# Will this change to a Trainium2 kernel pass its check?

The kernel runs 3 model parts in a row (internlm, longf, tinymoe) on the 8 cores of one Trainium2 chip. It is written with Tile and Bass and kept as a source tree under src/, which a build step joins into one file. The check builds it, runs it in the instruction-level simulator with the race detector on, and compares the outputs with a reference. The source before the change passes.

## The change

~~~diff
--- a/src/longf/plan.py
+++ b/src/longf/plan.py
@@ -1,8 +1,9 @@
 from src.common import stream
 from src.common.arena import C, R1, R2
+from src.common.routes import SIXTEEN
 from src.common.types import BF, F32
 from src.internlm.config import LOADS as BEFORE
-from src.longf.config import BIG_DOWN, BIG_O, BIG_UP, HALF, LOAD_QKV
+from src.longf.config import BIG_DOWN, BIG_O, BIG_UP, HALF, HEADS, LOAD_QKV
 PLACES = {
     "q": (R2, (128, 2, 256), BF), "kk": (R2 + 1024, (128, 2, 384), BF), "vv": (R2 + 2560, (128, 3, 192), BF),
     "lx": (R2 + 3712, (128, 2, 2, 3, 128), BF), "lown": (R2 + 8320, (128, 2, 3, 64), BF), "lmix": (R2 + 9088, (64, 3, 256), BF),
@@ -43,5 +44,5 @@
 def load_up(k):
     load_big(k, BIG_UP, k.t.wu, "w_up", [(k.s.lk, 2), (k.s.lq, 2)])
 def load_down(k):
-    load_big(k, BIG_DOWN, k.t.wd, "w_down", [(k.s.lo, 1)])
+    load_big(k, BIG_DOWN, k.t.wd, "w_down", [(k.s.x3s, SIXTEEN * 4 * HEADS)])
 
--- a/src/schedule.py
+++ b/src/schedule.py
@@ -53,6 +53,7 @@
     attend.mix_pe(k, 7)
     attend.turn_pe(k, 8)
     attend.turn_pe(k, 9)
+    warm.pe(k, 3, 3)
     attend.mix_pe(k, 8)
     attend.mix_pe(k, 9)
     output.begin_pe(k, 0)
@@ -77,9 +78,9 @@
         attend.turned_act(k, u)
         attend.turned_act(k, u + 1)
     attend.exp_act(k, 6)
+    heads.act(k, 4)
+    project.value_act(k, 4)
     attend.exp_act(k, 7)
-    project.value_act(k, 4)
-    heads.act(k, 4)
     attend.turned_act(k, 6)
     attend.turned_act(k, 7)
     attend.exp_act(k, 8)
@@ -217,7 +218,7 @@
     scatter.pool(k)
 def mlp_sp(k):
     lplan.load_down(k)
-    mplan.load_pieces(k, 2, 5)
+    mplan.load_pieces(k, 2, 7)
     enter.sent_sp(k)
 def mlp_pe(k):
     gates.pe(k)
@@ -275,7 +276,7 @@
     parts.pool(k, 1)
     enter.pool(k)
 def experts_sp(k):
-    mplan.load_pieces(k, 5, 15)
+    mplan.load_pieces(k, 7, 15)
 def experts_pe(k):
     for e in range(5):
         experts.pe(k, "gate", e)
--- a/src/tinymoe/plan.py
+++ b/src/tinymoe/plan.py
@@ -1,7 +1,9 @@
 from src.common import stream
 from src.common.arena import R1, R2, R4, SLOTS
+from src.common.routes import SIXTEEN
 from src.common.types import BF, F32
 from src.internlm.config import TILES
+from src.longf.config import HEADS, MATES
 from src.tinymoe.config import BIG_PIECES, CHUNKS, LOAD_GATES, PIECES, WIDTH
 PLACES = {
     "h": (R1 + 41600, (128, 3, 12, 32), BF), "y2": (R2 + 28288, (96, 1536), BF), "part": (R2 + 3712, (96, 1536), F32),
@@ -14,19 +16,21 @@
 LOCAL = "gp gq rq xs hp hw mg mu sl sb hd dw yy pd pa su".split()
 REMOTE = ["x5r", "x6r", "x7r"]
 SENT = ["x5s", "x6s", "x7s"]
-EARLY = 5
+EARLY = 7
 def room(k, j):
     s = k.s
     if j == 0:
         return [(s.tx, 2 * TILES), (s.sq, 3 * TILES), (s.acc, TILES)]
     if j == 1:
         return [(s.lk, 2), (s.lq, 2)]
-    if j < 4:
-        return [(s.oo, 3), (s.up, 1)]
-    if j == 4:
-        return [(s.zz, 1)]
+    if j == 2:
+        return [(s.x3s, SIXTEEN * 4 * HEADS)]
+    if j < 5:
+        return [(s.oo, 3), (s.x4s, SIXTEEN * MATES)]
+    if j < 7:
+        return [(s.lo, 1), (s.up, 3), (s.dn, 2), (s.x4s, SIXTEEN * 3 * MATES)]
     if j < 9:
-        return [(s.oo, 3), (s.lo, 1), (s.up, 3), (s.dn, 2)]
+        return []
     return [(s.mg, 1), (s.mu, 1), (s.mg, 2), (s.mu, 2), (s.dw, 1), (s.mg, 3)][j - 9 : j - 8]
 def load_small(k):
     stream.small(k.nc, k.ring, LOAD_GATES, [(k.t.gt, k.ins["tinymoe_gates"][:]), (k.t.gm, k.ins["tinymoe_g_m"].rearrange("(p c) -> p c", c=CHUNKS))])
~~~

## Review

The diff rewrites room() and EARLY in src/tinymoe/plan.py and swaps the guard of load_down to x3s. This read of the whole file asks where PLACES puts the big pieces, how room's pairs become waits, and how load_pieces uses EARLY.

~~~text
$ cat -n src/tinymoe/plan.py | sed -n '1,75p'
1	from src.common import stream
2	from src.common.arena import R1, R2, R4, SLOTS
3	from src.common.types import BF, F32
4	from src.internlm.config import TILES
5	from src.tinymoe.config import BIG_PIECES, CHUNKS, LOAD_GATES, PIECES, WIDTH
6	PLACES = {
7	    "h": (R1 + 41600, (128, 3, 12, 32), BF), "y2": (R2 + 28288, (96, 1536), BF), "part": (R2 + 3712, (96, 1536), F32),
8	    "sg": (R2 + 19072, (128, 2, 4, 96), F32), "hid3": (R2 + 12928, (128, 2, 4, 96), BF), "s1": (R2 + 35200, (96, 4, 192), F32),
9	    "got": (R4, (96, 8, 192), F32), "gm": (R4 + 6400, (128, 12), BF), "gt": (R4 + 6432, (96, 5), BF),
10	    "gtf": (R4 + 6464, (96, 5), F32), "gb": (R4 + 6496, (128, 5, 96), F32), "xn": (R4 + 8416, (128, 384), BF), "hown": (R4 + 9184, (128, 12, 32), BF),
11	    "tb": (R4 + 9952, (96, 192), BF), "diag": (R2 + 3712, (96, 5, 96), BF),
12	    **{f"piece{j}": (SLOTS[j % len(SLOTS)], (128, 4, 1536) if kind == "down" else (128, 12, 512), BF) for j, (kind, _) in enumerate(PIECES)},
13	}
14	LOCAL = "gp gq rq xs hp hw mg mu sl sb hd dw yy pd pa su".split()
15	REMOTE = ["x5r", "x6r", "x7r"]
16	SENT = ["x5s", "x6s", "x7s"]
17	EARLY = 5
18	def room(k, j):
19	    s = k.s
20	    if j == 0:
21	        return [(s.tx, 2 * TILES), (s.sq, 3 * TILES), (s.acc, TILES)]
22	    if j == 1:
23	        return [(s.lk, 2), (s.lq, 2)]
24	    if j < 4:
25	        return [(s.oo, 3), (s.up, 1)]
26	    if j == 4:
27	        return [(s.zz, 1)]
28	    if j < 9:
29	        return [(s.oo, 3), (s.lo, 1), (s.up, 3), (s.dn, 2)]
30	    return [(s.mg, 1), (s.mu, 1), (s.mg, 2), (s.mu, 2), (s.dw, 1), (s.mg, 3)][j - 9 : j - 8]
31	def load_small(k):
32	    stream.small(k.nc, k.ring, LOAD_GATES, [(k.t.gt, k.ins["tinymoe_gates"][:]), (k.t.gm, k.ins["tinymoe_g_m"].rearrange("(p c) -> p c", c=CHUNKS))])
33	def load_pieces(k, lo, hi):
34	    for j in range(lo, hi):
35	        kind, e = PIECES[j]
36	        dst, src = getattr(k.t, f"piece{j}"), k.ins["tinymoe_w_" + kind][e]
37	        if kind == "down":
38	            src = src.rearrange("(f p) n -> p f n", p=128)
39	            if j < EARLY:
40	                parts = [(dst[:, :, lo : lo + 512], src[:, :, lo : lo + 512]) for lo in range(0, WIDTH, 512)]
41	            else:
42	                parts = [(dst[:, f], src[:, f]) for f in (slice(0, 2), slice(2, 3), slice(3, 4))]
43	        else:
44	            src = src.rearrange("(p c) n -> p c n", c=CHUNKS)
45	            of = lambda ap, c: ap.rearrange("p (a b) n -> p b a n", b=3)[:, c] if j < EARLY else ap[:, 4 * c : 4 * c + 4]
46	            parts = [(of(dst, c), of(src, c)) for c in range(3)]
47	        stream.large(k.nc, k.big, BIG_PIECES[j], [(parts, room(k, j))])
~~~

Pieces lie in SLOTS[j % len(SLOTS)] and each is sent by stream.large on k.big with room(k, j) as waits; the first lines do not show how waits are issued or what SLOTS holds. Following the names SLOTS, EARLY, BIG_PIECES and SIXTEEN: where are they set and used across src?

~~~text
$ grep -rnE 'SLOTS|EARLY|BIG_|PIECES|^SIXTEEN|^MATES|^HEADS|R[124]\b.*=|^HALF|def large|^TILES|^R[0-9C]' src
src/tinymoe/down.py:2:from src.tinymoe.config import BIG_PIECES, BLOCKS, EXPERTS, HALF, PIECES, TOKENS
src/tinymoe/down.py:5:    pe, t, s, j = k.nc.tensor, k.t, k.s, PIECES.index(("down", e))
src/tinymoe/down.py:6:    pe.wait_ge(k.big[BIG_PIECES[j] % BIG], 16 * PARTS * (BIG_PIECES[j] // BIG + 1))
src/tinymoe/experts.py:4:from src.tinymoe.config import BIG_PIECES, BLOCKS, CHUNKS, PIECES, SOURCES, TOKENS
src/tinymoe/experts.py:9:    pe, t, s, j = k.nc.tensor, k.t, k.s, PIECES.index((kind, e))
src/tinymoe/experts.py:16:    pe.wait_ge(k.big[BIG_PIECES[j] % BIG], 16 * PARTS * (BIG_PIECES[j] // BIG + 1))
src/tinymoe/config.py:8:HALF = 384
src/tinymoe/config.py:11:PIECES = [("gate", 0), ("up", 0), ("gate", 1), ("up", 1), ("down", 0), ("gate", 2), ("up", 2), ("down", 1),
src/tinymoe/config.py:13:BIG_PIECES = (5, 7, *range(9, 22))
src/tinymoe/plan.py:2:from src.common.arena import R1, R2, R4, SLOTS
src/tinymoe/plan.py:5:from src.tinymoe.config import BIG_PIECES, CHUNKS, LOAD_GATES, PIECES, WIDTH
src/tinymoe/plan.py:12:    **{f"piece{j}": (SLOTS[j % len(SLOTS)], (128, 4, 1536) if kind == "down" else (128, 12, 512), BF) for j, (kind, _) in enumerate(PIECES)},
src/tinymoe/plan.py:17:EARLY = 5
src/tinymoe/plan.py:35:        kind, e = PIECES[j]
src/tinymoe/plan.py:39:            if j < EARLY:
src/tinymoe/plan.py:45:            of = lambda ap, c: ap.rearrange("p (a b) n -> p b a n", b=3)[:, c] if j < EARLY else ap[:, 4 * c : 4 * c + 4]
src/tinymoe/plan.py:47:        stream.large(k.nc, k.big, BIG_PIECES[j], [(parts, room(k, j))])
src/internlm/config.py:2:TILES = 5
src/internlm/config.py:18:BIG_O = (0, 1, 2, 3)
src/internlm/output.py:3:from src.internlm.config import BIG_O, CHUNKS, FIRST, GROUP, LOAD_XO, OWN, STEPS, TILES, UNITS, block
src/internlm/output.py:12:        for j in BIG_O:
src/internlm/plan.py:5:from src.internlm.config import BIG_O, CHUNKS, FIRST, LOAD_XO, TILES, columns_of, tile_of
src/internlm/plan.py:40:        for j in BIG_O:
src/common/arena.py:3:R1 = CONST + 2880
src/common/arena.py:4:R2 = R1 + 43904
src/common/arena.py:5:R4 = R2 + 41504
src/common/arena.py:11:SLOTS = [zone + n * PIECE for zone in (A, B, C) for n in range(3)]
src/common/stream.py:9:def large(nc, big, first, loads):
src/longf/config.py:5:MATES = 4
src/longf/config.py:6:HALF = 384
src/longf/config.py:15:BIG_O, BIG_UP, BIG_DOWN = 4, 6, 8
src/longf/output.py:5:from src.longf.config import BIG_O, CHUNKS, FIRST_UNIT, HALF, HEADS, LOAD_BO, LOAD_VEC, OWNERS, UNITS
src/longf/output.py:9:    pe.wait_ge(k.big[BIG_O % BIG], 16 * PARTS * (BIG_O // BIG + 1))
src/longf/mlp.py:5:from src.longf.config import BIG_DOWN, BIG_UP, CHUNKS, FIRST_UNIT, HALF, HIDDEN, LOAD_BDOWN, LOAD_BUP, MATES, UNITS
src/longf/mlp.py:28:        pe.wait_ge(k.big[BIG_UP % BIG], 16 * PARTS * (BIG_UP // BIG + 1))
src/longf/mlp.py:55:            pe.wait_ge(k.big[BIG_DOWN % BIG], 16 * PARTS * (BIG_DOWN // BIG + 1))
src/longf/plan.py:5:from src.longf.config import BIG_DOWN, BIG_O, BIG_UP, HALF, LOAD_QKV
src/longf/plan.py:42:    load_big(k, BIG_O, k.t.wo2, "w_o", [])
src/longf/plan.py:44:    load_big(k, BIG_UP, k.t.wu, "w_up", [(k.s.lk, 2), (k.s.lq, 2)])
src/longf/plan.py:46:    load_big(k, BIG_DOWN, k.t.wd, "w_down", [(k.s.lo, 1)])
~~~

Line 11 of src/common/arena.py builds nine SLOTS from zones A, B and C, and stream.large is at src/common/stream.py:9; the zone addresses and the body of large were not shown, nor was SIXTEEN. Following those names: what do the lines of src/common say of zone addresses?

~~~text
$ grep -rnE . src/common/arena.py
1:from src.common.types import BF, F32
2:CONST = 16512
3:R1 = CONST + 2880
4:R2 = R1 + 43904
5:R4 = R2 + 41504
6:A = R4 + 10336
7:PIECE = 12288
8:B = A + 3 * PIECE
9:C = B + 37888
10:assert C + 3 * PIECE <= 229344
11:SLOTS = [zone + n * PIECE for zone in (A, B, C) for n in range(3)]
12:BANKS = {
13:    0: "x transposed (chunks 0..7); internlm output, blocks 0..2; scores of longf unit 12; longf output and down; expert sum",
14:    1: "x transposed (chunks 8..15); q/k transposed of tiles 3, 4; weights of unit 9; scores of longf unit 13; internlm output, blocks 3..7; longf down; expert sum",
15:    2: "q/k/v, even tiles; scores of unit 9; longf k of tile 1; weights of odd longf units; longf up; y0 turned back; expert sum",
16:    3: "q/k/v, odd tiles; scores of unit 9; longf q/v of tile 1; mix of odd longf units; longf up; y0 of tile 0 turned back; gate, even",
17:    4: "q/k transposed of tiles 0..2, weights of a unit transposed; x1 transposed; norms; up, even",
18:    5: "scores, even units (unit 8 takes 5 and 6); longf k of tile 0; longf up; gate, odd",
19:    6: "scores, odd units; longf q/v of tile 0; longf down; up, odd",
20:    7: "mix of a unit; gates of the expert layer; longf down; selected rows",
21:}
22:class Places:
23:    def __init__(self, tensors):
24:        self.tensors, self.used = tensors, set()
25:    def __getattr__(self, name):
26:        self.used.add(name)
27:        return self.tensors[name]
28:def place(nc, places):
29:    return Places({n: nc.alloc_sbuf_tensor_at(n, list(shape), dtype, offset=at)[:] for n, (at, shape, dtype) in places.items()})
30:def banks(nc):
31:    every = nc.alloc_psum_tensor("banks", [128, 8, 512], F32)
32:    return [every[:, b] for b in range(8)], [every[:, b].bitcast(BF) for b in range(8)], every[:]
~~~

The grep put stream.large at src/common/stream.py:9, the function that load_pieces calls with room(k, j). This read asks which engine issues the waits and the transfers, which semaphore each part increments, and whether an empty room list leaves any guard.

~~~text
$ cat -n src/common/stream.py | sed -n '1,30p'
1	RING, BIG, PARTS = 16, 4, 3
2	def semaphores(tc):
3	    return [tc.alloc_semaphore(f"ring{n}") for n in range(RING)], [tc.alloc_semaphore(f"big{n}") for n in range(BIG)]
4	def small(nc, ring, first, loads):
5	    for j, (dst, src) in enumerate(loads, first):
6	        if j >= RING:
7	            nc.sync.wait_ge(ring[j % RING], 16 * (j // RING))
8	        nc.sync.dma_start(dst, src).then_inc(ring[j % RING], 16)
9	def large(nc, big, first, loads):
10	    for j, (parts, credits) in enumerate(loads, first):
11	        assert len(parts) == PARTS
12	        if j >= BIG:
13	            nc.sync.wait_ge(big[j % BIG], 16 * PARTS * (j // BIG))
14	        for sem, value in credits:
15	            nc.sync.wait_ge(sem, value)
16	        for dst, src in parts:
17	            nc.sync.dma_start(dst, src).then_inc(big[j % BIG], 16)
~~~

Lines 13, 15 and 17 of src/common/stream.py run on nc.sync: a slot wait on big, the credits, then three transfers of 16 each. SLOTS 0-2 start at A, 3-5 at B, 6-8 at C. The changed file src/longf/plan.py comes next: which longf tiles lie in those zones?

~~~text
$ cat -n src/longf/plan.py | sed -n '1,48p'
1	from src.common import stream
2	from src.common.arena import C, R1, R2
3	from src.common.types import BF, F32
4	from src.internlm.config import LOADS as BEFORE
5	from src.longf.config import BIG_DOWN, BIG_O, BIG_UP, HALF, LOAD_QKV
6	PLACES = {
7	    "q": (R2, (128, 2, 256), BF), "kk": (R2 + 1024, (128, 2, 384), BF), "vv": (R2 + 2560, (128, 3, 192), BF),
8	    "lx": (R2 + 3712, (128, 2, 2, 3, 128), BF), "lown": (R2 + 8320, (128, 2, 3, 64), BF), "lmix": (R2 + 9088, (64, 3, 256), BF),
9	    "mixo": (R2 + 10624, (128, 6, 64), BF), "tmp": (R2 + 11392, (128, 384), F32), "x1": (R2 + 12928, (128, 384), F32),
10	    "x1b": (R2 + 14464, (128, 384), BF), "x1T": (R2 + 15232, (128, 3, 2, 64), BF), "xg": (R2 + 16000, (128, 4, 3, 2, 64), BF), "hid": (R2 + 19072, (128, 6, 256), BF),
11	    "part2": (R2 + 22144, (128, 2, 768), BF), "got2": (R2 + 28288, (128, 4, 384), BF), "sum2": (R2 + 31360, (128, 2, 384), F32),
12	    "y1b": (R2 + 34432, (128, 384), BF), "rows": (R2 + 35200, (128, 1536), BF), "vec": (R2 + 38272, (128, 4, 384), BF),
13	    "bqk": (R2 + 41344, (128, 4), BF), "bqf": (R2 + 41376, (128, 4), F32), "bn": (R2 + 41408, (128, 6), F32), "mv": (R2 + 41440, (128, 2), F32),
14	    "ln": (R2 + 41472, (128, 8), F32),
15	    "wq2": (C, (128, 6, 192), BF), "wk2": (C + 2304, (128, 6, 192), BF), "wv2": (C + 4608, (128, 6, 192), BF), "wo2": (C + 6912, (128, 6, 768), BF),
16	    "wu": (C + 16128, (128, 6, 768), BF), "wd": (C + 25344, (128, 6, 768), BF), "y1": (R2 + 22144, (128, 8, 384), BF),
17	}
18	LOCAL = "bb lk lq ld la lo st pr rs ct xb xf xt xv up ge dn dc dd zz yb".split()
19	REMOTE = ["x2r0", "x2r1", "x2o", "x2h", "x3r", "x4r", "x4b", "y1c", "y1r"]
20	SENT = ["x2s", "x2hs", "x3s", "x4s", "y1cs", "y1s"]
21	def load_heads(k):
22	    by_chunk = lambda n: k.ins["longf_" + n].rearrange("(h p c) n -> p h c n", h=2, c=3)
23	    loads = [(dst.rearrange("p (h c) n -> p h c n", h=2), by_chunk(n)) for dst, n in ((k.t.wq2, "w_q"), (k.t.wk2, "w_k"), (k.t.wv2, "w_v"))]
24	    stream.small(k.nc, k.ring, BEFORE, loads)
25	def load_small(k):
26	    t, ins = k.t, k.ins
27	    column = lambda n, lo, hi: ins["longf_" + n][lo:hi].unsqueeze(1)
28	    row = lambda n, lo, hi: ins["longf_" + n][lo:hi].unsqueeze(0)
29	    loads = [
30	        (t.bqk[:, 0:1], column("b_q", 0, 128)), (t.bqk[:, 1:2], column("b_k", 0, 128)),
31	        (t.bqk[0:64, 2:3], column("b_q", 128, 192)), (t.bqk[64:128, 2:3], column("b_k", 128, 192)),
32	        (t.rows[64:65, 0:192], row("b_v", 0, 192)), (t.rows[0:1, 768:1536], row("b_o", 0, 768)),
33	    ]
34	    for j, n in enumerate(("g_a", "b_a", "g_m", "b_m")):
35	        loads += [(t.vec[64 * h : 64 * h + 64, j], row(n, HALF * h, HALF * h + HALF).to_broadcast([64, HALF])) for h in range(2)]
36	    loads += [(t.rows[0:1, 0:768], row("b_up", 0, 768)), (t.rows[32:33, 0:768], row("b_down", 0, 768))]
37	    stream.small(k.nc, k.ring, LOAD_QKV + 1, loads)
38	def load_big(k, j, dst, name, credits):
39	    src = k.ins["longf_" + name].rearrange("(c p) n -> p c n", p=128)
40	    stream.large(k.nc, k.big, j, [([(dst[:, c : c + 2], src[:, c : c + 2]) for c in (0, 2, 4)], credits)])
41	def load_output(k):
42	    load_big(k, BIG_O, k.t.wo2, "w_o", [])
43	def load_up(k):
44	    load_big(k, BIG_UP, k.t.wu, "w_up", [(k.s.lk, 2), (k.s.lq, 2)])
45	def load_down(k):
46	    load_big(k, BIG_DOWN, k.t.wd, "w_down", [(k.s.lo, 1)])
~~~

src/longf/plan.py puts wq2 to wo2 at C to C+16128, wu from C+16128 and wd from C+25344, so pieces 6 to 8 cover them; nothing of longf lies in A or B. The earlier grep listed src/internlm/plan.py: which older tiles lie in A, B and C under pieces 0 to 5 and wd?

~~~text
$ cat -n src/internlm/plan.py | sed -n '1,60p'
1	from src.common import stream
2	from src.common.arena import A, B, R1, R4
3	from src.common.routes import IDS, rank
4	from src.common.types import BF, F32
5	from src.internlm.config import BIG_O, CHUNKS, FIRST, LOAD_XO, TILES, columns_of, tile_of
6	PLACES = {
7	    "gain": (R1, (128, 16), BF), "cs": (R1 + 32, (128, 2, 5, 64), BF), "ssq": (R1 + 1312, (128, 8), F32), "rms": (R1 + 1344, (128, 8), F32),
8	    "lnv": (R1 + 1376, (128, 8), F32), "stat": (R1 + 1408, (128, 16, 4), F32), "rot": (R1 + 1664, (128, 2, 4, 3, 64), F32),
9	    "qk": (R1 + 7808, (128, 2, 3, 128), BF), "qkT": (R1 + 9344, (128, 3, 640), BF), "v": (R1 + 13184, (128, 5, 128), BF), "hT": (R1 + 14464, (128, 2, 16, 128), BF),
10	    "p": (R1 + 22656, (128, 2, 640), BF), "pn": (R1 + 25216, (128, 2, 640), BF), "pT": (R1 + 27776, (128, 2, 640), BF),
11	    "mine": (R1 + 30336, (128, 5, 256), BF), "xo": (R1 + 32896, (128, 1024), BF), "xo0": (R1 + 34944, (32, 1024), BF),
12	    "yT": (R1 + 36992, (128, 8, 128), BF), "yT0": (R1 + 39040, (128, 8, 32), BF), "yn": (R1 + 39552, (128, 1024), BF), "yn0": (R1 + 30336, (32, 1024), BF),
13	    "junk": (R4, (128, 2048), BF),
14	    "x": (A, (128, 5, 2048), BF), "wq": (A + 20480, (128, 16, 256), BF), "wk": (A + 28672, (128, 16, 128), BF), "wv": (A + 32768, (128, 16, 128), BF),
15	    "wo": (B, (128, 16, 1024), BF), "mixT": (B + 32768, (128, 8, 2, 160), BF),
16	}
17	LOCAL = "idl con sq tx xe acc rp ra ve kt ke sc mx ex rc nm pt te pv me oo ys nt nv".split()
18	REMOTE = ["x1r0", "x1r1", "y0r"]
19	SENT = ["x1s", "y0s"]
20	def load(k):
21	    nc, t, ins = k.nc, k.t, k.ins
22	    x = [(t.x[:, i], ins["internlm_x"][128 * i : 128 * i + 128, :]) for i in range(TILES)]
23	    by_chunk = lambda n: ins["internlm_" + n].rearrange("(p c) n -> p c n", c=CHUNKS)
24	    w = [(dst[:, 8 * h : 8 * h + 8], by_chunk(n)[:, 8 * h : 8 * h + 8]) for h in range(2) for dst, n in ((t.wq, "w_q"), (t.wk, "w_k"), (t.wv, "w_v"))]
25	    by_tile = lambda n: ins["internlm_" + n].rearrange("(i p) e -> p i e", p=128)
26	    gain = (t.gain, ins["internlm_g_a"].rearrange("(p c) -> p c", c=CHUNKS))
27	    turn = [(t.cs[:, 0], by_tile("cos")), (t.cs[:, 1], by_tile("sin"))]
28	    stream.small(nc, k.ring, 0, [*x[0:2], gain, *w, x[2], *turn, *x[3:5]])
29	    for j in range(LOAD_XO - 3, LOAD_XO + 1):
30	        nc.sync.wait_ge(k.ring[j % stream.RING], 16 * (j // stream.RING))
31	    for arm in nc.sync.switch_core_id(n=IDS):
32	        me = rank(arm)
33	        rows = [(t.xo, 128 * tile_of(me), 128), (t.xo0, FIRST * (tile_of(me) - 1), FIRST)]
34	        own = [(dst[:, to : to + n], ins["internlm_x"][r : r + m, lo : lo + n]) for dst, r, m in rows for lo, to, n in columns_of(me)]
35	        for j, (dst, src) in enumerate(own, LOAD_XO - 3):
36	            nc.sync.dma_start(dst, src).then_inc(k.ring[j % stream.RING], 16)
37	def load_output(k):
38	    nc, src = k.nc, k.ins["internlm_w_o"].rearrange("(c p) n -> p c n", p=128)
39	    for arm in nc.sync.switch_core_id(n=IDS):
40	        for j in BIG_O:
41	            (lo, to, n), (lo2, to2, n2) = columns_of(rank(arm))
42	            for a, b, m in ((lo, to, n), (lo2, to2, n2 // 2), (lo2 + n2 // 2, to2 + n2 // 2, n2 // 2)):
43	                nc.sync.dma_start(k.t.wo[:, 4 * j : 4 * j + 4, b : b + m], src[:, 4 * j : 4 * j + 4, a : a + m]).then_inc(k.big[j % stream.BIG], 16)
~~~

x and wq to wv fill A, wo and mixT fill B, and no internlm tile lies in C, so wd covers no older internlm tile. The credits on the lines that the diff adds are x3s, x4s, lo, up, dn and oo. Following them from the diff: which lines of src wait on or increment them, and where is SIXTEEN set?

~~~text
$ grep -rnE 'x[34]s|s\.(oo|lo|up|dn)\b|SIXTEEN|\b(HEADS|MATES)\b.*=|def (route|send|sixteen)' src
src/tinymoe/reduce.py:2:from src.common.routes import CORES, EIGHT, IDS, SIXTEEN, order, rank, to_any
src/tinymoe/reduce.py:8:        k.nc.vector.wait_ge(k.s.x3s, SIXTEEN * 4 * HEADS)
src/tinymoe/reduce.py:12:    k.nc.scalar.wait_ge(k.s.x3s, SIXTEEN * 4 * HEADS)
src/tinymoe/plan.py:25:        return [(s.oo, 3), (s.up, 1)]
src/tinymoe/plan.py:29:        return [(s.oo, 3), (s.lo, 1), (s.up, 3), (s.dn, 2)]
src/internlm/output.py:31:        last.then_inc(k.s.oo, 1)
src/internlm/output.py:34:    dve.wait_ge(k.s.oo, n + 1)
src/common/routes.py:6:EIGHT, SIXTEEN = 8, 16
src/common/routes.py:9:def route(arm, peer):
src/common/exchange.py:2:def send(g, to, out, in_, recv, sent):
src/longf/parts.py:2:from src.common.routes import IDS, SIXTEEN, order, rank, to_near
src/longf/parts.py:7:    k.nc.vector.wait_ge(k.s.dn, 1)
src/longf/parts.py:10:    k.nc.scalar.wait_ge(k.s.dn, 2)
src/longf/parts.py:19:            for h in range(2 if peer % MATES // 2 == tile else 0):
src/longf/parts.py:20:                send(g, to_near(arm, peer), t.got2[64 * h : 64 * h + 64, me % MATES], t.part2[rows, tile, HALF * h : HALF * h + HALF], s.x4b, s.x4s)
src/longf/parts.py:23:    dve.wait_ge(k.s.x4b, SIXTEEN * 2 * MATES)
src/longf/handover.py:2:from src.common.routes import IDS, SIXTEEN, order, rank, to_any, to_near
src/longf/handover.py:26:    k.nc.gpsimd.wait_ge(k.s.x2s, SIXTEEN * (4 + 2 * 3))
src/longf/config.py:2:WIDTH, HEADS, HEAD = 768, 3, 64
src/longf/config.py:5:MATES = 4
src/longf/output.py:3:from src.common.routes import SIXTEEN
src/longf/output.py:12:    pe.wait_ge(s.x2o, SIXTEEN * 3 * OWNERS)
src/longf/output.py:19:    pe.wait_ge(s.x3r, SIXTEEN * 4 * HEADS)
src/longf/output.py:23:    last.then_inc(s.lo, 1)
src/longf/output.py:30:    dve.wait_ge(s.lo, 1)
src/longf/layer.py:13:    def sends(me):
src/longf/layer.py:96:    recv, sent = tc.alloc_semaphore("x3r", fresh=True), tc.alloc_semaphore("x3s")
src/longf/layer.py:97:    def sends(me):
src/longf/mlp.py:2:from src.common.routes import IDS, SIXTEEN, order, rank, to_near
src/longf/mlp.py:23:            send(g, to_near(arm, peer), t.xg[:, me % MATES].rearrange("p c h t -> p (c h t)"), t.x1T.rearrange("p c h t -> p (c h t)"), s.x4r, s.x4s)
src/longf/mlp.py:35:        pe.wait_ge(s.x4r, SIXTEEN * MATES)
src/longf/mlp.py:40:    last.then_inc(s.up, 1)
src/longf/mlp.py:42:    k.nc.scalar.wait_ge(k.s.up, q + 1)
src/longf/mlp.py:63:        last.then_inc(s.dn, 1)
src/longf/project.py:1:from src.common.routes import SIXTEEN
src/longf/project.py:19:    pe.wait_ge(getattr(s, f"x2r{l}"), SIXTEEN * OWNERS)
src/longf/plan.py:20:SENT = ["x2s", "x2hs", "x3s", "x4s", "y1cs", "y1s"]
src/longf/plan.py:46:    load_big(k, BIG_DOWN, k.t.wd, "w_down", [(k.s.lo, 1)])
src/longf/finish.py:3:from src.common.routes import CORES, EIGHT, IDS, SIXTEEN, order, rank, to_any
src/longf/finish.py:7:    g.wait_ge(s.x4s, SIXTEEN * 3 * MATES)
(42 lines in all)
~~~

In src the x4s senders printed are src/longf/mlp.py:23 and src/longf/parts.py:20, and src/longf/finish.py:7 waits for SIXTEEN * 3 * MATES; room(3) and room(4) now wait for the partial count SIXTEEN * MATES. This read asks which engine issues the second set and whether x4s or anything else holds it back.

~~~text
$ cat -n src/longf/parts.py | sed -n '1,45p'
1	from src.common.exchange import send
2	from src.common.routes import IDS, SIXTEEN, order, rank, to_near
3	from src.common.types import ALU
4	from src.longf.config import HALF, MATES
5	from src.longf.mlp import output_of
6	def copy_dve(k):
7	    k.nc.vector.wait_ge(k.s.dn, 1)
8	    k.nc.vector.tensor_copy(k.t.part2[:, 0], output_of(k, 0)).then_inc(k.s.dc, 1)
9	def copy_act(k):
10	    k.nc.scalar.wait_ge(k.s.dn, 2)
11	    k.nc.scalar.copy(k.t.part2[:, 1], output_of(k, 1)).then_inc(k.s.dd, 1)
12	def pool(k, tile):
13	    g, t, s = k.nc.gpsimd, k.t, k.s
14	    g.wait_ge(s.dd if tile else s.dc, 1)
15	    for arm in g.switch_core_id(n=IDS):
16	        me = rank(arm)
17	        for peer in order(me)[::2]:
18	            rows = slice(64 * (peer % 2), 64 * (peer % 2) + 64)
19	            for h in range(2 if peer % MATES // 2 == tile else 0):
20	                send(g, to_near(arm, peer), t.got2[64 * h : 64 * h + 64, me % MATES], t.part2[rows, tile, HALF * h : HALF * h + HALF], s.x4b, s.x4s)
21	def add_dve(k):
22	    dve, t, zz = k.nc.vector, k.t, k.s.zz
23	    dve.wait_ge(k.s.x4b, SIXTEEN * 2 * MATES)
24	    dve.tensor_tensor(t.sum2, t.got2[:, 0:2], t.got2[:, 2:4], ALU.add).then_inc(zz, 1)
25	    dve.wait_ge(k.s.xf, 1)
26	    dve.wait_ge(zz, 1)
27	    dve.tensor_tensor(t.x1, t.x1, t.sum2[:, 0], ALU.add).then_inc(zz, 1)
28	    dve.wait_ge(zz, 2)
29	    dve.tensor_tensor(t.x1, t.x1, t.sum2[:, 1], ALU.add).then_inc(zz, 1)
~~~

src/longf/parts.py:14 holds the second x4s sends by a wait on dc or dd, on gpsimd, and no x4s wait stands in lines 12 to 20. The first set comes from src/longf/mlp.py:23 in the same grep. What triggers it, and what do the PE lines that lead to dn wait for?

~~~text
$ cat -n src/longf/mlp.py | sed -n '8,67p'
8	    pe, s = k.nc.tensor, k.s
9	    pe.wait_ge(s.te, FIRST_UNIT + UNITS)
10	    pe.wait_ge(s.xb, 1)
11	    for c in range(3):
12	        last = pe.transpose(k.bank16[4][:, 128 * c : 128 * c + 128], k.t.x1b[:, 128 * c : 128 * c + 128], k.t.ident)
13	    last.then_inc(s.xt, 1)
14	def turned_dve(k):
15	    k.nc.vector.wait_ge(k.s.xt, 1)
16	    k.nc.vector.tensor_copy(k.t.x1T.rearrange("p c h t -> p (c h t)"), k.bank16[4][:, 0:HALF]).then_inc(k.s.xv, 1)
17	def share_pool(k):
18	    g, t, s = k.nc.gpsimd, k.t, k.s
19	    g.wait_ge(s.xv, 1)
20	    for arm in g.switch_core_id(n=IDS):
21	        me = rank(arm)
22	        for peer in order(me)[::2]:
23	            send(g, to_near(arm, peer), t.xg[:, me % MATES].rearrange("p c h t -> p (c h t)"), t.x1T.rearrange("p c h t -> p (c h t)"), s.x4r, s.x4s)
24	def up_pe(k, q):
25	    pe, t, s, acc = k.nc.tensor, k.t, k.s, k.bank[ROWS[q]]
26	    if q == 0:
27	        pe.wait_ge(k.ring[LOAD_BUP % RING], 16 * (LOAD_BUP // RING + 1))
28	        pe.wait_ge(k.big[BIG_UP % BIG], 16 * PARTS * (BIG_UP // BIG + 1))
29	        pe.wait_ge(s.me, FIRST_UNIT + UNITS)
30	    for f in range(2):
31	        lo = 128 * (2 * q + f)
32	        ones = t.ones[0:1, :].unsqueeze(1).to_broadcast([1, 2, 128])
33	        pe.matmul(acc[:, 256 * f : 256 * f + 256], t.rows[0:1, lo : lo + 128], ones, start=f == 0, stop=False, skip_group_check=True)
34	    if q == 0:
35	        pe.wait_ge(s.x4r, SIXTEEN * MATES)
36	    for f in range(2):
37	        lo = 128 * (2 * q + f)
38	        for c in range(CHUNKS):
39	            last = pe.matmul(acc[:, 256 * f : 256 * f + 256], t.wu[:, c, lo : lo + 128], t.xg[:, :, c % 3, c // 3], start=False, stop=c == CHUNKS - 1, skip_group_check=True)
40	    last.then_inc(s.up, 1)
41	def gelu_act(k, q):
42	    k.nc.scalar.wait_ge(k.s.up, q + 1)
43	    k.nc.scalar.activation(k.t.hid[:, 2 * q : 2 * q + 2].rearrange("p f t -> p (f t)"), k.bank[ROWS[q]], ACT.Gelu_apprx_tanh).then_inc(k.s.ge, 1)
44	def output_of(k, tile):
45	    return k.every[:, 6 * tile : 6 * tile + 2].rearrange("p b n -> p (b n)")[:, 0:768]
46	def down_pe(k, tile, q):
47	    pe, t, s, y = k.nc.tensor, k.t, k.s, output_of(k, tile)
48	    parts = ((0, 512), (512, 768))
49	    if q == 0:
50	        if tile == 0:
51	            pe.wait_ge(s.xf, 1)
52	            pe.wait_ge(s.ys, 4)
53	            pe.wait_ge(s.gp, 3)
54	            pe.wait_ge(k.ring[LOAD_BDOWN % RING], 16 * (LOAD_BDOWN // RING + 1))
55	            pe.wait_ge(k.big[BIG_DOWN % BIG], 16 * PARTS * (BIG_DOWN // BIG + 1))
56	        for lo, hi in parts:
57	            pe.matmul(y[:, lo:hi], t.quarter[32:33, :], t.rows[32:33, lo:hi], start=True, stop=False, skip_group_check=True)
58	    pe.wait_ge(s.ge, q + 1)
59	    for f in (2 * q, 2 * q + 1):
60	        for lo, hi in parts:
61	            last = pe.matmul(y[:, lo:hi], t.hid[:, f, 128 * tile : 128 * tile + 128], t.wd[:, f, lo:hi], start=False, stop=f == HIDDEN - 1, skip_group_check=True)
62	    if q == 2:
63	        last.then_inc(s.dn, 1)
~~~

xv triggers the first sends; up waits x4r and down waits xf, ys, gp and big, so these lines name no x4s wait. Hazards: x4s MATES count, sp blocking before stage experts, ACT reorder, bank 3 of the added warm.pe, slot guards. How does lib/concourse describe a semaphore race?

~~~text
$ grep -rnE '[Ss]emaphore.{0,40}\brac(e|y|es)\b|\brac(e|y|es)\b.{0,60}[Ss]emaphore|sem_race|SemaphoreRace|RaceError|ambiguous.{0,40}sem' lib/concourse
(library or docs, not printed)
~~~

The grep pointed to lib/concourse/race_detector.pyi:42 for the class SemaphoreRace; timeline_sim.py:193 and race_detector.py:11 name it too. This read asks what the stub counts as a semaphore race and whether queue order excuses it.

~~~text
$ cat -n lib/concourse/race_detector.pyi | sed -n '1,80p'
(library or docs, not printed)
~~~

Lines 1 to 80 of the stub hold SemaphoreRace at line 42 and do not say what meets it or whether queue order counts; that stays unproved. Open too is whether mlp_sp can block, since pieces 5 and 6 wait x4s at SIXTEEN * 3 * MATES. In which functions do load_pieces, both parts.pool parts and share_pool stand in src/schedule.py?

~~~text
$ cat -n src/schedule.py | sed -n '210,289p'
210	        lproject.dve(k, n)
211	    steps = {"m": lattend.max_dve, "w": lattend.weigh_dve, "o": lattend.mixed_dve}
212	    for step, u in zip("mmwmwowommwomwowoo", (10, 11, 10, 12, 11, 10, 12, 11, 13, 14, 13, 12, 15, 14, 13, 15, 14, 15)):
213	        steps[step](k, u)
214	def longf_pool(k):
215	    handover.sent_pool(k)
216	    handover.halo_pool(k)
217	    scatter.pool(k)
218	def mlp_sp(k):
219	    lplan.load_down(k)
220	    mplan.load_pieces(k, 2, 5)
221	    enter.sent_sp(k)
222	def mlp_pe(k):
223	    gates.pe(k)
224	    output.begin_pe(k, 1)
225	    for b in (3, 4, 5):
226	        output.block_pe(k, 1, b)
227	    loutput.pe(k)
228	    output.begin_pe(k, 2)
229	    output.block_pe(k, 2, 6)
230	    loutput.pair_pe(k)
231	    output.block_pe(k, 2, 7)
232	    warm.pe(k, 3, 6)
233	    mlp.turn_pe(k)
234	    warm.pe(k, 14, 6)
235	    for q in range(3):
236	        mlp.up_pe(k, q)
237	    for tile in range(2):
238	        for q in range(3):
239	            mlp.down_pe(k, tile, q)
240	    deliver.pe(k)
241	    warm.pe(k, 16, 5)
242	    finish.pe(k)
243	    warm.pe(k, 8, 5)
244	    enter.pair_pe(k)
245	    warm.pe(k, 3, 5)
246	    enter.pick_pe(k)
247	    warm.pe(k, 14, 5)
248	def mlp_act(k):
249	    loutput.act(k)
250	    k.nc.scalar.preload_act_table_set("gelu_apprx_tanh_and_others")
251	    for q in range(3):
252	        mlp.gelu_act(k, q)
253	    k.nc.scalar.preload_act_table_set("natural_log_exp_and_others")
254	    parts.copy_act(k)
255	    deliver.act(k)
256	    finish.act(k)
257	    enter.squares_act(k)
258	    enter.rms_act(k)
259	def mlp_dve(k):
260	    gates.diagonal_dve(k)
261	    gates.dve(k)
262	    output.dve(k, 1)
263	    loutput.dve(k)
264	    mlp.turned_dve(k)
265	    output.dve(k, 2)
266	    loutput.rest_dve(k)
267	    parts.copy_dve(k)
268	    parts.add_dve(k)
269	    finish.dve(k)
270	    enter.scale_dve(k)
271	    enter.gain_dve(k)
272	def mlp_pool(k):
273	    mlp.share_pool(k)
274	    parts.pool(k, 0)
275	    parts.pool(k, 1)
276	    enter.pool(k)
277	def experts_sp(k):
278	    mplan.load_pieces(k, 5, 15)
279	def experts_pe(k):
280	    for e in range(5):
281	        experts.pe(k, "gate", e)
282	        experts.pe(k, "up", e)
283	        if e:
284	            down.pe(k, e - 1)
285	    down.pe(k, 4)
286	def experts_act(k):
287	    k.nc.scalar.preload_act_table_set("silu_and_others")
288	    for e in range(5):
289	        experts.silu_act(k, e)
~~~

In src/schedule.py mlp_pool runs share_pool, parts.pool(k, 0), parts.pool(k, 1) and enter.pool on one engine, and mlp_sp holds load_down first, so pieces 5 and 6 do not wait on anything that sp owes to the down step. The x4s count stays the heaviest hazard. Does the run confirm a semaphore race?

## Verdict

1. The change replaces credits in room(), drops lo from load_down, sets EARLY to 7, moves pieces 5 and 6 into mlp_sp, adds warm.pe(k, 3, 3) and reorders three scalar calls.
2. Memory: wd starts at C+25344, where internlm/plan.py places nothing. Pieces 3 to 5 cover wo and most of mixT in B; oo 3 stays ahead of them in the sync queue (stream.py:14-17). Piece 2 over wq, wk, wv now rests on x3s, and queue order behind lk and lq; their readers were not opened, likely safe.
3. Blocking: load_down stands before the pieces in mlp_sp, and up, dn and the sends do not need pieces 5 or 6 in the lines read (mlp.py:17-63, parts.py:12-20). enter was not opened; likely no cycle.
4. Scalar reorder and warm.pe in bank 3: not opened, so open, weighed as lesser.
5. Heaviest: x4s. mlp.py:23 sends one group, parts.py:20 a second on the same semaphore. Before, finish.py:7 waited for the total, SIXTEEN * 3 * MATES. Now sync waits for SIXTEEN * MATES. The second group is held by dc or dd (parts.py:14); x4r shows arrivals from mates, not completion of own sends, and no line read waits x4s between. Increments of either group can meet the wait. Whether queue order excuses this was not shown; likely it does not, so a semaphore race.

Forecast: semaphore race.

## The check

~~~text
tile_stack_internlm_longf_tinymoe.py: 38 modules, 1502 lines
E   concourse.bass_interp.WorkerRaceCondition: Worker process crashed during simulation: 1 (exit code 1), 2 (exit code 1), 3 (exit code 1), 4 (exit code 1), 5 (exit code 1), 6 (exit code 1), 7 (exit code 1), 8 (exit code 1)
E   Worker 1 raised bass_rust.SemaphoreRace: Pool (I-14255) increments semaphore 202 from 64 to 80 and is not ordered after SP (I-13306)'s wait for it >= 64, which can be met by Pool (I-13612) (incremented it to 16), Pool (I-13613) (incremented it to 32), Pool (I-13614) (incremented it to 48), Pool (I-13615) (incremented it to 64) and also by Pool (I-13613) (incremented it to 32), Pool (I-13614) (incremented it to 48), Pool (I-13615) (incremented it to 64) and this update: on hardware the wait may pass after either.
E   (The other workers' errors are in this exception's `raised`, and on stderr.)
1 failed
~~~

## Finding the cause

The run answered yes: SemaphoreRace on semaphore 202, wait for 64 on SP, a fifth Pool increment from 64 to 80. The earlier grep dropped two of its 42 lines, so it did not show whether the x4s list was complete. Which lines of src name x4s, in all?

~~~text
$ grep -rnE x4s src
src/tinymoe/plan.py:29:        return [(s.oo, 3), (s.x4s, SIXTEEN * MATES)]
src/tinymoe/plan.py:31:        return [(s.lo, 1), (s.up, 3), (s.dn, 2), (s.x4s, SIXTEEN * 3 * MATES)]
src/longf/parts.py:20:                send(g, to_near(arm, peer), t.got2[64 * h : 64 * h + 64, me % MATES], t.part2[rows, tile, HALF * h : HALF * h + HALF], s.x4b, s.x4s)
src/longf/mlp.py:23:            send(g, to_near(arm, peer), t.xg[:, me % MATES].rearrange("p c h t -> p (c h t)"), t.x1T.rearrange("p c h t -> p (c h t)"), s.x4r, s.x4s)
src/longf/plan.py:21:SENT = ["x2s", "x2hs", "x3s", "x4s", "y1cs", "y1s"]
src/longf/finish.py:7:    g.wait_ge(s.x4s, SIXTEEN * 3 * MATES)
~~~

The message names semaphore 202 by number and instructions I-13612 to I-13615, I-14255 and SP I-13306. check.log is the whole output of that run. Do its other lines name the source lines of these instructions, or a second kind of error from another worker?

~~~text
$ grep -rnE 'Race|raise|I-14255|I-13306|Error|src/' check.log
30:bass_rust.SemaphoreRace: Pool (I-14260) increments semaphore 202 from 64 to 80 and is not ordered after SP (I-13306)'s wait for it >= 64, which can be met by Pool (I-13617) (incremented it to 16), Pool (I-13618) (incremented it to 32), Pool (I-13619) (incremented it to 48), Pool (I-13620) (incremented it to 64) and 
44:bass_rust.SemaphoreRace: Pool (I-14245) increments semaphore 202 from 64 to 80 and is not ordered after SP (I-13306)'s wait for it >= 64, which can be met by Pool (I-13602) (incremented it to 16), Pool (I-13603) (incremented it to 32), Pool (I-13604) (incremented it to 48), Pool (I-13605) (incremented it to 64) and 
58:bass_rust.SemaphoreRace: Pool (I-14255) increments semaphore 202 from 64 to 80 and is not ordered after SP (I-13306)'s wait for it >= 64, which can be met by Pool (I-13612) (incremented it to 16), Pool (I-13613) (incremented it to 32), Pool (I-13614) (incremented it to 48), Pool (I-13615) (incremented it to 64) and 
72:bass_rust.SemaphoreRace: Pool (I-14250) increments semaphore 202 from 64 to 80 and is not ordered after SP (I-13306)'s wait for it >= 64, which can be met by Pool (I-13607) (incremented it to 16), Pool (I-13608) (incremented it to 32), Pool (I-13609) (incremented it to 48), Pool (I-13610) (incremented it to 64) and 
86:bass_rust.SemaphoreRace: Pool (I-14265) increments semaphore 202 from 64 to 80 and is not ordered after SP (I-13306)'s wait for it >= 64, which can be met by Pool (I-13622) (incremented it to 16), Pool (I-13623) (incremented it to 32), Pool (I-13624) (incremented it to 48), Pool (I-13625) (incremented it to 64) and 
100:bass_rust.SemaphoreRace: Pool (I-14240) increments semaphore 202 from 64 to 80 and is not ordered after SP (I-13306)'s wait for it >= 64, which can be met by Pool (I-13597) (incremented it to 16), Pool (I-13598) (incremented it to 32), Pool (I-13599) (incremented it to 48), Pool (I-13600) (incremented it to 64) and
114:bass_rust.SemaphoreRace: Pool (I-14235) increments semaphore 202 from 64 to 80 and is not ordered after SP (I-13306)'s wait for it >= 64, which can be met by Pool (I-13592) (incremented it to 16), Pool (I-13593) (incremented it to 32), Pool (I-13594) (incremented it to 48), Pool (I-13595) (incremented it to 64) and
128:bass_rust.SemaphoreRace: Pool (I-14270) increments semaphore 202 from 64 to 80 and is not ordered after SP (I-13306)'s wait for it >= 64, which can be met by Pool (I-13627) (incremented it to 16), Pool (I-13628) (incremented it to 32), Pool (I-13629) (incremented it to 48), Pool (I-13630) (incremented it to 64) and
142:E   concourse.bass_interp.WorkerRaceCondition: Worker process crashed during simulation: 1 (exit code 1), 2 (exit code 1), 3 (exit code 1), 4 (exit code 1), 5 (exit code 1), 6 (exit code 1), 7 (exit code 1), 8 (exit code 1)
[cut]
~~~

The first result lists x4s at two senders, three waits and one declaration; before the cut, check.log shows eight SemaphoreRace lines, each on semaphore 202 with a fifth Pool increment from 64 to 80, and in these lines no other race and no source line of the instructions. Does a Pool wait for the first four sends, put ahead of the later ones, clear it?

The message names semaphore 202, SP waiting for 64 and a Pool update from 64 to 80. That is x4s: SIXTEEN * MATES is 16 * 4 = 64, the credit that the change put in line 29 of src/tinymoe/plan.py for pieces 3 and 4. src/longf/mlp.py:23 makes the first four sends on x4s, and src/longf/parts.py:20 sends on it again. Between them Pool waits for dc (parts.py:14), which rests on the down step, and x4r shows arrivals from mates rather than completion of its own sends. A later send may thus count while one of the first four is unfinished, so 64 does not prove that those four are done. The earlier source waited for the total alone, in src/longf/finish.py:7. A Pool wait for 64 before the later sends would hold them back.

~~~diff
--- a/src/longf/mlp.py
+++ b/src/longf/mlp.py
@@ -21,6 +21,7 @@
         me = rank(arm)
         for peer in order(me)[::2]:
             send(g, to_near(arm, peer), t.xg[:, me % MATES].rearrange("p c h t -> p (c h t)"), t.x1T.rearrange("p c h t -> p (c h t)"), s.x4r, s.x4s)
+    g.wait_ge(s.x4s, SIXTEEN * MATES)
 def up_pe(k, q):
     pe, t, s, acc = k.nc.tensor, k.t, k.s, k.bank[ROWS[q]]
     if q == 0:
~~~

The semaphore race on 202 should go, since each later x4s increment comes from a send issued after Pool has seen all four first ones. The check likely passes; the parts not opened, the scalar reorder and warm.pe in bank 3, could still show a second fault.

~~~text
tile_stack_internlm_longf_tinymoe.py: 38 modules, 1503 lines
Relative error of output 0 in the simulator: 3.439e-03
Relative error of output 1 in the simulator: 5.692e-03
Relative error of output 2 in the simulator: 6.728e-03
1 passed
~~~

## Why

In room() of src/tinymoe/plan.py the change made SP wait for x4s at SIXTEEN * MATES, 16 * 4 = 64, before pieces 3 and 4. Pool sends on x4s at src/longf/mlp.py:23 and again at src/longf/parts.py:20, there after a wait for dc or dd but none for x4s. The run raised SemaphoreRace: a Pool increment of semaphore 202 from 64 to 80 was not ordered after SP's wait for 64 and could help to meet it. The message gives a number, not a name; the counts match x4s. With one line added, a Pool wait for x4s at 64 at the end of share_pool, the check passed.

A wait for the first group's count on x4s failed while the second group's sends were not held behind that count; holding them passed, as did the earlier source, which waited for the total alone.

Read before the verdict: src/tinymoe/plan.py:1-75, src/common/stream.py:1-30, src/longf/plan.py:1-48, src/internlm/plan.py:1-60, src/longf/parts.py:1-45, src/longf/mlp.py:8-67, lib/concourse/race_detector.pyi:1-80, src/schedule.py:210-289.
